# Will this change to a Trainium2 kernel pass its check?

The kernel runs 3 model parts in a row (electra, cnx2, lstm) on the 8 cores of one Trainium2 chip. It is written with Tile and Bass and kept as a source tree under src/, which a build step joins into one file. The check builds it, runs it in the instruction-level simulator with the race detector on, and compares the outputs with a reference. The source before the change passes.

## The change

~~~diff
--- a/src/cnx2/loads.py
+++ b/src/cnx2/loads.py
@@ -5,8 +5,8 @@
 from src.cnx2.config import D, HALF, KT, MT, TAPS
 class Block:
     pass
-def load(env, b):
-    w, I, add = Block(), lambda n: env.ins[f"cnx2_{n}{b}"], env.stream.add
+def load(env, b, w):
+    I, add = lambda n: env.ins[f"cnx2_{n}{b}"], env.stream.add
     w.up, w.down, w.up_tiles = [], [], []
     def up(k):
         t = env.tile(f"c_wup{b}{k}", [128, 2, HALF], BF16)
@@ -22,12 +22,11 @@
         add(partial(up, k))
     for k in range(0, MT, 4):
         add(partial(down, k))
-    return w
-def vectors(env, b, w):
+def vectors(env, b, w, queue):
     I = lambda n: env.ins[f"cnx2_{n}{b}"]
     parts = [("taps", I("taps").rearrange("j d -> (j d)"))] + [(n, I(n)) for n in ("grn", "g_a", "b_a", "b_down", "ls", "b_up")]
     w.rows = Rows(env, f"c_rows{b}", parts)
-    env.stream.load(w.rows.loads(), queue=env.nc.gpsimd)
+    env.stream.load(w.rows.loads(), queue=queue)
 def columns(env, b, w):
     w.rows.columns(env.tile(f"c_cols{b}", [128, 128], F32), plan.VECS)
     w.bl = env.tile(f"c_bl{b}", [128, KT], F32)
--- a/src/electra/loads.py
+++ b/src/electra/loads.py
@@ -1,5 +1,4 @@
 from functools import partial
-from concourse import bass
 from src.common.consts import BF16, F32
 from src.common.vecs import Rows
 from src.electra import plan
@@ -36,10 +35,6 @@
         w.wup.append(t[:])
         w.up_tiles.append(t)
         load([(t, t[:], I("w_up")[128 * k:128 * k + 128, :])])
-    pid = pool.partition_id()
-    w.xr = env.tile("e_xr", [OWN, D], BF16)
-    load([(w.xr, w.xr[0:LOW, :], I("x")[bass.ds(pid * LOW, LOW), :]), (w.xr, w.xr[LOW:OWN, :], I("x")[bass.ds(pid * HIGH + SPLIT, HIGH), :])], queue=pool)
-    env.c.per_core(env.stream, pool, pid)
     down = I("w_down").rearrange("(k p) n -> p k n", p=128)
     def down_tiles(k):
         t = env.tile(f"e_wdn{k}", [128, 4, D], BF16)
@@ -47,6 +42,17 @@
         return [(t, t[:], down[:, k:k + 4, :])]
     for k in range(0, HT, 4):
         add(partial(down_tiles, k))
+def own_rows(env, w):
+    w.xr = env.tile("e_xr", [OWN, D], BF16)
+    def routes(r):
+        pieces, at = [(w.xr[0:LOW, :], w.x[r // 4][LOW * (r % 4):LOW * (r % 4) + LOW, :])], LOW
+        row, end = SPLIT + HIGH * r, SPLIT + HIGH * (r + 1)
+        while row < end:
+            n = min(end, row // 128 * 128 + 128) - row
+            pieces.append((w.xr[at:at + n, :], w.x[row // 128][row % 128:row % 128 + n, :]))
+            row, at = row + n, at + n
+        return [(r, pieces)]
+    env.ex.send(routes, lambda r: [w.xr[:]])
 def vectors(env, w):
     nc = env.nc
     w.rows.columns(env.tile("e_cols", [128, 128], F32), plan.VECS)
--- a/src/lstm/loads.py
+++ b/src/lstm/loads.py
@@ -12,30 +12,30 @@
     cols = [bass.ds(pid * OWN + D * g, OWN) for g in range(GATES)]
     w_in = I("w_in").rearrange("(k p) n -> p k n", p=128)
     back = I("w_back").rearrange("(r n) c -> r n c", r=8)
-    head, tail = back[:, 0:A, :].rearrange("r p n -> p r n"), back[:, A:OWN, :].rearrange("r (k p) n -> k r p n", p=16)
+    head, tail = back[:, 0:A, :].rearrange("r p n -> p r n"), back[:, A:OWN, :]
     def first():
         w.h0, w.c0 = env.tile("l_start", [SEQ, D], BF16), env.tile("l_c0", [SEQ, OWN], BF16)
         return [(w.h0, w.h0[:], I("h0")[:, :]), (w.c0, w.c0[:], I("c0")[:, bass.ds(pid * OWN, OWN)])]
+    def vectors():
+        w.rows = Rows(env, "l_rows", [("b_in", I("b_in")[0:6 * 128])] + [(n, I(n)) for n in ("b_o", "b_mup", "b_mdown", "g_m", "b_m")])
+        t, bias = w.rows.t, I("b_in").rearrange("(g n) -> g n", g=GATES)
+        return [(t, t[0:4, :], bias[:, bass.ds(pid * OWN, A)]),
+                (t, t[4:6, :].rearrange("q (h c) -> q h c", h=2), bias.rearrange("(q h) n -> q h n", h=2)[:, :, bass.ds(pid * OWN + A, B)]),
+                *w.rows.loads(skip=("b_in",))]
     def tiles(n, out, k):
         t = env.tile(f"l_w{n}{k}", [128, 4, GATES, OWN], BF16)
         out += [t[:, i, :, :] for i in range(4)]
         w.tiles[n].append(t)
         if n == "b" and k >= KA:
-            return [(t, t[:, i, g, :], tail[i][:, :, c]) for i in range(4) for g, c in enumerate(cols)]
+            return [(t, t[:, :, g, :], tail[:, :, c]) for g, c in enumerate(cols)]
         return [(t, t[:, :, g, :], (w_in if n == "i" else head)[:, k:k + 4, c]) for g, c in enumerate(cols)]
+    env.c.per_core(env.stream, env.nc.sync, pid)
     add(first)
+    add(vectors)
     for n, out in (("i", w.wi), ("b", w.wb)):
         for k in range(0, KT, 4):
             add(partial(tiles, n, out, k))
     return w
-def vectors(env, w):
-    I, pool = lambda n: env.ins["lstm_" + n], env.nc.gpsimd
-    pid = pool.partition_id()
-    w.rows = Rows(env, "l_rows", [("b_in", I("b_in")[0:6 * 128])] + [(n, I(n)) for n in ("b_o", "b_mup", "b_mdown", "g_m", "b_m")])
-    t, bias = w.rows.t, I("b_in").rearrange("(g n) -> g n", g=GATES)
-    env.stream.load([(t, t[0:4, :], bias[:, bass.ds(pid * OWN, A)]),
-                     (t, t[4:6, :].rearrange("q (h c) -> q h c", h=2), bias.rearrange("(q h) n -> q h n", h=2)[:, :, bass.ds(pid * OWN + A, B)]),
-                     *w.rows.loads(skip=("b_in",))], queue=pool)
 def post(env, w):
     I, add = lambda n: env.ins["lstm_" + n], env.stream.add
     w.up, w.down = [], []
@@ -44,8 +44,7 @@
         if not tail:
             w.o = env.tile("l_wo", [128, KA, OWN], BF16), env.tile("l_wot", [128, KT - KA, OWN], BF16)
             return [(w.o[0], w.o[0][:], w_o[:, 0:A, :].rearrange("r p c -> p r c"))]
-        rest = w_o[:, A:OWN, :].rearrange("r (k p) c -> k r p c", p=16)
-        return [(w.o[1], w.o[1][:, k, :], rest[k]) for k in range(KT - KA)]
+        return [(w.o[1], w.o[1][:], w_o[:, A:OWN, :])]
     def up_tiles(k):
         t = env.tile(f"l_wup{k}", [128, 4, HOWN], BF16)
         w.up += [t[:, i, :] for i in range(4)]
--- a/src/lstm/recur.py
+++ b/src/lstm/recur.py
@@ -38,16 +38,19 @@
     def warm(self, n):
         self.env.fill.warm(n, plan.WARM)
 BEHIND = {4: [(0, "project")], 6: [(0, "norm")], 7: [(0, "up", 0), (0, "up", 1)], 8: [(0, "up", 2), (0, "down", 0)],
-          9: [(0, "down", 1), (0, "down", 2)], 10: [(1, "project")], 11: [(0, "fold")]}
-TAIL = [(2, "project"), (1, "norm"), (0, "warm", 6), (2, "norm"), (2, "up", 0), (2, "up", 1), (2, "up", 2), (2, "down", 0), (2, "down", 1), (2, "down", 2),
-        (1, "up", 0), (1, "up", 1), (1, "up", 2), (1, "down", 0), (1, "down", 1), (1, "down", 2), (0, "store"), (2, "fold"), (1, "fold"), (2, "store"), (1, "store")]
+          9: [(0, "down", 1), (0, "down", 2)], 10: [(1, "project")], 11: [(1, "norm")]}
+TAIL = [(2, "project"), (1, "up", 0), (1, "up", 1), (1, "up", 2), (1, "down", 0), (1, "down", 1), (1, "down", 2), (2, "norm"), (2, "up", 0), (2, "up", 1),
+        (2, "up", 2), (2, "down", 0), (2, "down", 1), (2, "down", 2), (0, "fold"), (1, "fold"), (0, "store"), (2, "fold"), (1, "store"), (2, "store")]
+TURNS = {0: (32, 96), 1: (96, 160), 2: (160, 224), 3: (224, 288), 4: (288, 384)}
 WARM = 3
 def first(env, w, s0):
     now = gates.Gates(env, 0)
     now.bias(w)
     now.state(w, 0, s0[:])
     return now
-def run(env, w, now, xk, cell, buf):
+def run(env, w, now, x, cell, buf):
+    xk = x.t
+    x.turn(0, SEQ)
     batches, steps = [Behind(env, w, xk, buf, b) for b in range(len(BATCHES))], Steps(env, cell)
     for i in range(STEPS):
         if i == 0:
@@ -58,6 +61,8 @@
         env.stream.go(1, begun=(steps.begun, steps.n))
         prev = buf.trail[:, :, SEQ * i:SEQ * i + SEQ]
         share(env, h, prev)
+        if i in TURNS:
+            x.turn(*TURNS[i])
         if i == 0:
             now.drive(w, xk, step=1)
         if i % 2 == 0 and i + 2 < STEPS:
--- a/src/lstm/share.py
+++ b/src/lstm/share.py
@@ -1,6 +1,6 @@
 from src.lstm.config import KA, KT
 from src.lstm.step import UP
 def share(env, h, dst):
-    env.ex.gather([(dst[:, KA:KT, :], h[UP, 1, :], "R (k p) f -> S (R p) k f", {"k": KT - KA}),
+    env.ex.gather([(dst[:, KA:KT, :], h[UP, 1, :], "R (p k) f -> S (R p) k f", {"k": KT - KA}),
                    (dst[:, 0:KA, :], h[:, 0, :], "R p f -> S p R f", {})], [dst])
 
--- a/src/lstm/start.py
+++ b/src/lstm/start.py
@@ -7,7 +7,7 @@
     hp, s0, cell = env.tile("l_startp", [SEQ, KT * 128], BF16), env.tile("l_s0", [128, KT, SEQ], BF16), env.tile("l_cell", [128, 2, SEQ], F32)
     h = w.h0[:].rearrange("s (r n) -> s r n", r=8)
     nc.gpsimd.tensor_copy(out=hp[:, 0:KA * A].rearrange("s (r p) -> s r p", p=A), in_=h[:, :, 0:A])
-    nc.gpsimd.tensor_copy(out=hp[:, KA * A:].rearrange("s (k r p) -> s k r p", r=8, p=16), in_=h[:, :, A:OWN].rearrange("s r (k p) -> s k r p", p=16))
+    nc.gpsimd.tensor_copy(out=hp[:, KA * A:].rearrange("s (k r p) -> s k r p", r=8, p=16), in_=h[:, :, A:OWN].rearrange("s r (p k) -> s k r p", p=16))
     tp = env.bank(plan.START, [128, KT, SEQ], BF16, "l_h0tp")
     transposes(nc, tp, hp[:], SEQ, KT, eye)
     nc.vector.tensor_copy(out=s0[:], in_=tp[:])
@@ -17,9 +17,9 @@
     nc.vector.tensor_copy(out=cell[:, 0, :], in_=tp[:, 0, :])
     nc.vector.tensor_copy(out=cell[B:128, 1, :], in_=tp[B:128, 1, :])
     return s0, cell
-def by_feature(env, xT):
-    xk, nc = env.tile("l_xk", [128, XT, TOKENS], BF16), env.nc
-    for lo, hi, copy in ((0, 32, nc.vector.tensor_copy), (32, 96, nc.vector.tensor_copy), (96, 192, nc.vector.tensor_copy), (192, 384, nc.gpsimd.tensor_copy)):
-        copy(out=xk[:, :, lo:hi].rearrange("p k t -> p t k"), in_=xT[:, lo:hi, :])
-    return xk
+class ByFeature:
+    def __init__(self, env, xT):
+        self.nc, self.xT, self.t = env.nc, xT, env.tile("l_xk", [128, XT, TOKENS], BF16)
+    def turn(self, lo, hi):
+        self.nc.vector.tensor_copy(out=self.t[:, :, lo:hi].rearrange("p k t -> p t k"), in_=self.xT[:, lo:hi, :])
 
--- a/src/schedule.py
+++ b/src/schedule.py
@@ -13,11 +13,14 @@
 EXP, SQRT, SIGMOID = (getattr(mybir.ActivationFunctionType, n) for n in ("Exp", "Sqrt", "Sigmoid"))
 def electra(env, w, wc, sh):
     env.fill.warm(14, e_plan.WARM)
-    mixed = mix.mix(env, w, *attend.queries(env, w))
+    queries = attend.queries(env, w)
+    e_loads.own_rows(env, w)
+    mixed = mix.mix(env, w, *queries)
     mix.to_tokens(env, mixed, sh.mixK)
+    wl = l_loads.gates(env)
     env.preload(SQRT)
     e_loads.vectors(env, w)
-    c_loads.vectors(env, 1, wc[1])
+    c_loads.vectors(env, 1, wc[1], env.nc.gpsimd)
     c_loads.columns(env, 0, wc[0])
     c_loads.diagonals(env, 0, wc[0])
     env.fill("dve", 20)
@@ -27,6 +30,7 @@
     window.fill(env, yT, sh.win)
     e_hand.collect(env, e_hand.rows(env, w, v, rn), sh.lo, sh.hi)
     env.fill.warm(14, e_plan.WARM)
+    return wl
 def block(env, b, blocks, win, x, sh):
     w = blocks[b]
     h = conv.norm(env, b, w, conv.conv(env, b, w, win))
@@ -50,15 +54,15 @@
     env.fill.warm(16, c_plan.WARM)
     win = window.next_window(env, x, sh.po[0], sh.pr[0])
     window.keep(env, x, sh.pr[0])
-    l_loads.vectors(env, wl)
+    env.c.selectors()
     x = block(env, 1, w, win, x, sh)
     window.add_own(env, x, sh.po[1])
     down.merge(env, sh.po[1], sh.pr[1], halo=False)
     s0, cell = start.start(env, wl)
     env.preload(SIGMOID)
     x2 = window.output(env, x, sh.pr[1])
-    env.stream.go()
     l_loads.post(env, wl)
+    env.stream.go(2)
     c_hand.publish(env, x2, sh.xT)
     l_loads.split(env, wl)
     return x2, s0, cell
@@ -70,16 +74,15 @@
         env.fill = Fill(env)
         env.c = Consts(nc, arena)
         env.preload(EXP)
-        we = e_loads.first(env)
+        we, wc = e_loads.first(env), [c_loads.Block() for _ in range(2)]
+        c_loads.vectors(env, 0, wc[0], nc.scalar)
         sh = Shared(env)
         with exchange.opened(tc, sh.all(), 12) as env.ex:
             e_loads.second(env, we)
-            wc = [c_loads.load(env, b) for b in range(2)]
-            c_loads.vectors(env, 0, wc[0])
+            for b in range(2):
+                c_loads.load(env, b, wc[b])
             env.stream.go(5)
-            electra(env, we, wc, sh)
-            wl = l_loads.gates(env)
-            env.c.selectors()
+            wl = electra(env, we, wc, sh)
             x2, s0, cell = cnx2(env, wc, wl, sh)
             c_hand.collect(env, c_hand.rows(env, x2), sh.y1c)
             now = recur.first(env, wl, s0)
@@ -89,5 +92,5 @@
             c_hand.store(env, sh.y1c)
         buf = recur.Buffers(env)
         with exchange.opened(tc, buf.all(), 24) as env.ex:
-            recur.run(env, wl, now, start.by_feature(env, sh.xT), cell, buf)
+            recur.run(env, wl, now, start.ByFeature(env, sh.xT), cell, buf)
 
~~~

## Review

The diff moves the by-feature copies of xT into ByFeature.turn, called inside recur.run at the steps named in TURNS. This call reads src/lstm/recur.py whole: which tokens of l_xk does each step read, and does every read come after the turn that writes those tokens?

~~~text
$ cat -n src/lstm/recur.py | sed -n '1,80p'
1	from functools import partial
2	from concourse import mybir
3	from src.common.consts import BF16, F32
4	from src.lstm import fold, gates, loads, mlp, out, plan
5	from src.lstm.share import share
6	from src.lstm.step import BANKS, Steps
7	from src.lstm.config import BATCHES, D, KT, SEQ, STEPS, T, TOKENS
8	SQRT = mybir.ActivationFunctionType.Sqrt
9	class Buffers:
10	    def __init__(self, env):
11	        n = range(len(BATCHES))
12	        self.trail = env.tile("l_trail", [128, KT, TOKENS], BF16)
13	        self.x, self.got, self.out = ([env.tile(f"l_{t}{b}", [T, D], BF16) for b in n] for t in ("x", "got", "out"))
14	        self.stats = [env.tile(f"l_xst{b}", [T, 8, 6], F32) for b in n]
15	        for t in self.out:
16	            env.nc.gpsimd.memset(t[:], 0.0)
17	    def all(self):
18	        return [t[:] for t in (self.trail, *self.x, *self.stats, *self.got, *self.out)]
19	class Behind:
20	    def __init__(self, env, w, xk, buf, b):
21	        self.env, self.w, self.xk, self.buf, self.b = env, w, xk, buf, b
22	    def project(self):
23	        out.project(self.env, self.w, self.b, self.xk, self.buf.trail, self.buf.x[self.b], self.buf.stats[self.b])
24	    def norm(self):
25	        zT = mlp.norm(self.env, self.b, self.buf.x[self.b], self.buf.stats[self.b], last=self.b == len(BATCHES) - 1)
26	        self.mlp = mlp.Mlp(self.env, self.w, self.b, zT)
27	    def up(self, m):
28	        self.mlp.up(m)
29	    def down(self, n):
30	        self.mlp.down(n)
31	        if n == 2:
32	            self.mlp.send(self.buf.got[self.b])
33	    def fold(self):
34	        y2 = fold.fold(self.env, self.w, self.b, self.buf.x[self.b], self.buf.got[self.b])
35	        fold.collect(self.env, self.b, y2, self.buf.out[self.b])
36	    def store(self):
37	        fold.store(self.env, self.b, self.buf.out[self.b])
38	    def warm(self, n):
39	        self.env.fill.warm(n, plan.WARM)
40	BEHIND = {4: [(0, "project")], 6: [(0, "norm")], 7: [(0, "up", 0), (0, "up", 1)], 8: [(0, "up", 2), (0, "down", 0)],
41	          9: [(0, "down", 1), (0, "down", 2)], 10: [(1, "project")], 11: [(0, "fold")]}
42	TAIL = [(2, "project"), (1, "norm"), (0, "warm", 6), (2, "norm"), (2, "up", 0), (2, "up", 1), (2, "up", 2), (2, "down", 0), (2, "down", 1), (2, "down", 2),
43	        (1, "up", 0), (1, "up", 1), (1, "up", 2), (1, "down", 0), (1, "down", 1), (1, "down", 2), (0, "store"), (2, "fold"), (1, "fold"), (2, "store"), (1, "store")]
44	WARM = 3
45	def first(env, w, s0):
46	    now = gates.Gates(env, 0)
47	    now.bias(w)
48	    now.state(w, 0, s0[:])
49	    return now
50	def run(env, w, now, xk, cell, buf):
51	    batches, steps = [Behind(env, w, xk, buf, b) for b in range(len(BATCHES))], Steps(env, cell)
52	    for i in range(STEPS):
53	        if i == 0:
54	            products, reads = [partial(now.drive, w, xk, (b,), step=0) for b in range(BANKS)], [*w.tiles["i"], w.wiB, xk]
55	        else:
56	            products, reads = [partial(now.state, w, i, prev, (b,)) for b in range(BANKS)], [*w.tiles["b"], w.wbB, buf.trail]
57	        h = steps.run(now.tiles, i, products, reads)
58	        env.stream.go(1, begun=(steps.begun, steps.n))
59	        prev = buf.trail[:, :, SEQ * i:SEQ * i + SEQ]
60	        share(env, h, prev)
61	        if i == 0:
62	            now.drive(w, xk, step=1)
63	        if i % 2 == 0 and i + 2 < STEPS:
64	            then = gates.Gates(env, i // 2 + 1)
65	            then.bias(w)
66	            then.drive(w, xk, (2, 0))
67	        elif i % 2 and i + 1 < STEPS:
68	            then.drive(w, xk, (1,))
69	        if i == 5:
70	            loads.fold_norm(env, w)
71	        for b, stage, *args in BEHIND.get(i, ()):
72	            getattr(batches[b], stage)(*args)
73	        if i + 1 < STEPS:
74	            if i not in BEHIND:
75	                then.warm(WARM)
76	            if i % 2:
77	                now = then
78	    env.preload(SQRT)
79	    for b, stage, *args in TAIL:
80	        getattr(batches[b], stage)(*args)
~~~

recur.py printed the calls: then.drive(w, xk, (2, 0)) runs at even i with i + 2 < STEPS and then.drive(w, xk, (1,)) at odd i with i + 1 < STEPS, so which tokens each reads is decided in Gates. From line 64, this call reads src/lstm/gates.py: which columns of xk does drive with banks (2, 0) read for Gates(1) at i = 0, where the turn has only reached token 96?

~~~text
$ cat -n src/lstm/gates.py | sed -n '1,60p'
1	from src.common.consts import F32
2	from src.lstm import plan
3	from src.lstm.config import A, KT, SEQ, XT
4	SLOTS = ((0, 1), (2, 3, 4), (5,))
5	BIAS = (4, 5, 0, 1, 2, 3)
6	def stationary(w, small, slot, k):
7	    return small[:, k, 128 * slot:128 * slot + 128] if slot < 2 else w[k][:, slot - 2, 0:A]
8	class Gates:
9	    def __init__(self, env, pair):
10	        self.env, self.pair = env, pair
11	        self.tiles = [env.bank(bank, [128, n, 2, SEQ], F32, f"l_g{pair}_{bank}") for bank, n in zip(plan.GATE_BANKS[pair % 2], (2, 3, 8))]
12	    def bias(self, w, banks=(0, 1, 2)):
13	        for b in banks:
14	            for i, c in enumerate(SLOTS[b]):
15	                lhsT, rhs = w.rows.on_partitions("b_in", BIAS[c], 2 * SEQ)
16	                self.add(self.tiles[b][:, i, :, :].rearrange("p b q -> p (b q)"), lhsT, rhs, start=i == 0)
17	    def drive(self, w, xk, banks=(0, 1, 2), step=None):
18	        which, n = (slice(0, 2), 2) if step is None else (slice(step % 2, step % 2 + 1), 1)
19	        at, done = SEQ * (2 * self.pair + which.start), []
20	        for b in banks:
21	            for i, c in enumerate(SLOTS[b]):
22	                out = self.tiles[b][:, i, which, :].rearrange("p b q -> p (b q)")
23	                done += [self.add(out, stationary(w.wi, w.wiB, c, k), xk[:, k % XT, at:at + n * SEQ]) for k in range(KT)]
24	        return done[0], done[-1]
25	    def add(self, out, lhsT, rhs, start=False):
26	        return self.env.nc.tensor.matmul(out=out, lhsT=lhsT, rhs=rhs, start=start, stop=False, skip_group_check=True)
27	    def warm(self, n):
28	        rest = self.tiles[2][:].rearrange("p s b q -> p (s b q)")[:, 2 * SEQ:]
29	        for _ in range(n):
30	            self.env.nc.tensor.matmul(out=rest, lhsT=self.env.c.eye[:], rhs=self.env.c.ones[:, 0:512 - 2 * SEQ], start=False, stop=True, skip_group_check=True)
31	    def state(self, w, step, prev, banks=(0, 1, 2)):
32	        done = [self.add(self.tiles[b][:, i, step % 2, :], stationary(w.wb, w.wbB, c, k), prev[:, k, :])
33	                for b in banks for i, c in enumerate(SLOTS[b]) for k in range(KT)]
34	        return done[0], done[-1]
~~~

gates.py line 19 starts the read at SEQ times twice the pair and line 23 takes n times SEQ columns, for XT chunks of xk; the value of SEQ was not in those lines. TURNS in the diff uses plain token numbers. This call opens the constants imported from src/lstm/config.py: what are SEQ, STEPS, XT, KT, KA, A and B?

~~~text
$ grep -rnE = src/lstm/config.py
1:STEPS, SEQ, D, HID = 12, 32, 1536, 3072
2:TOKENS, X = STEPS * SEQ, 768
3:KT, XT = D // 128, X // 128
4:OWN, HOWN = D // 8, HID // 8
5:HT = HOWN // 128
6:EPS = 1e-5
7:EIGHT = ("core_a", "core_b", "hbm")
8:SPEC = {"lstm_w_o": (None, EIGHT), "lstm_b_o": (EIGHT,), "lstm_w_mup": (None, EIGHT), "lstm_b_mup": (EIGHT,), "lstm_w_mdown": (EIGHT, None)}
9:GATES = 4
10:A, B = 128, 64
11:KA = 8
12:BATCHES = ((0, 4), (4, 8), (8, 12))
13:T = 128
~~~

config.py gives SEQ 32 and STEPS 12. At i = 0 Gates(1).drive reads xk tokens 32*2 = 64 to 64 + 2*32 = 128, while the two turns cover 0 to 32 and 32 to 96; tokens 96 to 128 lack a writer before it. Where in lib/ is a read of unwritten or released memory detected?

~~~text
$ grep -rnE '[Uu]ninit|unwritten|never written|before (it is |being )?writ|without .*writ|read.before.write|stale' lib/concourse
(library or docs, not printed)
~~~

The unwritten-read question stays with lib/. Beside it stands placement: what lay in the bytes of l_xk before. From the name l_xk in the diff, this call asks where src/ places l_xk and the tiles l_trail, e_xr and l_rows, and who else is named with them.

~~~text
$ grep -rnE 'l_xk|l_trail|e_xr|l_rows|c_rows|l_start' src
src/electra/plan.py:10:    Slot("e_xr", 1024, "load", "proj"), Slot("e_wo", 4096, "load", "proj"),
src/electra/loads.py:40:    w.xr = env.tile("e_xr", [OWN, D], BF16)
src/cnx2/plan.py:8:        Slot(f"c_rows{_b}", 256, "load", f"up{_b}"),
src/cnx2/loads.py:29:    w.rows = Rows(env, f"c_rows{b}", parts)
src/lstm/recur.py:12:        self.trail = env.tile("l_trail", [128, KT, TOKENS], BF16)
src/lstm/start.py:7:    hp, s0, cell = env.tile("l_startp", [SEQ, KT * 128], BF16), env.tile("l_s0", [128, KT, SEQ], BF16), env.tile("l_cell", [128, 2, SEQ], F32)
src/lstm/start.py:21:    xk, nc = env.tile("l_xk", [128, XT, TOKENS], BF16), env.nc
src/lstm/plan.py:5:    Slot("l_rows", 256, "conv0", "tail"), Slot("l_cols", 512, "conv0", "tail"),
src/lstm/plan.py:6:    Slot("l_start", 3072, "conv0", "pass"), Slot("l_startp", 3072, "conv0", "pass"), Slot("l_c0", 384, "conv0", "pass"),
src/lstm/plan.py:11:    Slot("l_xk", 4608, "pass", "tail"), Slot("l_trail", 9216, "pass", "tail"),
src/lstm/loads.py:17:        w.h0, w.c0 = env.tile("l_start", [SEQ, D], BF16), env.tile("l_c0", [SEQ, OWN], BF16)
src/lstm/loads.py:34:    w.rows = Rows(env, "l_rows", [("b_in", I("b_in")[0:6 * 128])] + [(n, I(n)) for n in ("b_o", "b_mup", "b_mdown", "g_m", "b_m")])
~~~

The lib/ lines show check_uninitialized_reads in lib/concourse/timeline_sim.py near 176 and 287, and start.py 21 places l_xk by the slot in src/lstm/plan.py 11, life from pass to tail. This call reads that plan: do the lives of l_rows, l_start and the gate weights match their loads, and which banks do the gate pairs use?

~~~text
$ cat -n src/lstm/plan.py | sed -n '1,50p'
1	from src.common.arena import Slot
2	from src.lstm.config import BATCHES
3	SLOTS = [
4	    *(Slot(f"l_w{n}{k}", 6144, "conv0", "recur") for n in "ib" for k in (0, 4, 8)), Slot("l_wiB", 6144, "up1", "recur"), Slot("l_wbB", 6144, "up1", "recur"),
5	    Slot("l_rows", 256, "conv0", "tail"), Slot("l_cols", 512, "conv0", "tail"),
6	    Slot("l_start", 3072, "conv0", "pass"), Slot("l_startp", 3072, "conv0", "pass"), Slot("l_c0", 384, "conv0", "pass"),
7	    Slot("l_s0", 768, "conv0", "recur"), Slot("l_cell", 256, "conv0", "recur"),
8	    Slot("l_wo", 3072, "pass", "tail"), Slot("l_wot", 1536, "pass", "tail"), *(Slot(f"l_wup{k}", 3072, "pass", "tail") for k in (0, 4, 8)), *(Slot(f"l_wdn{k}", 3072, "pass", "tail") for k in range(3)),
9	    Slot("l_wg", 9216, "up1", "tail"), Slot("l_bg", 64, "up1", "tail"),
10	    Slot("l_selv", 4608, "pass", "pass"), Slot("l_sel", 2304, "pass", "tail"),
11	    Slot("l_xk", 4608, "pass", "tail"), Slot("l_trail", 9216, "pass", "tail"),
12	    *(Slot(f"l_a{i}", 768, "recur", "recur") for i in range(2)), *(Slot(f"l_t{i}", 1024, "recur", "recur") for i in range(2)),
13	    *(Slot(f"l_h{i}", 128, "recur", "recur") for i in range(2)),
14	]
15	for _b in range(len(BATCHES)):
16	    SLOTS += [Slot(f"l_x{_b}", 3072, "pass", "tail"), Slot(f"l_xst{_b}", 192, "pass", "tail"), Slot(f"l_got{_b}", 3072, "pass", "tail"),
17	              Slot(f"l_out{_b}", 3072, "pass", "tail")]
18	for _b in range(2):
19	    SLOTS += [Slot(f"l_xo{_b}", 384, "recur", "tail"), Slot(f"l_xos{_b}", 64, "recur", "tail"), Slot(f"l_n{_b}", 64, "recur", "tail"),
20	              Slot(f"l_z{_b}", 3072, "recur", "tail"), Slot(f"l_zT{_b}", 3072, "recur", "tail"), Slot(f"l_hid{_b}", 768, "recur", "tail"),
21	              Slot(f"l_part{_b}", 3072, "recur", "tail"), Slot(f"l_y{_b}", 3072, "recur", "tail")]
22	GATE_BANKS = ((0, 1, 2), (3, 4, 5))
23	POST = ((6, 7), (6, 7), (2, 3))
24	LAST, WARM = (1, 4, 5), 0
25	START, VECS = 6, 7
~~~

The plan states lives by phase name. From Slot and the name conv0 in the result of the grep, this call asks where src/ defines the phase order and Slot, and where the arena and stream functions are defined.

~~~text
$ grep -rnE 'PHASES|class |Slot =|def (go|add|load|per_core|selectors|tile|bank|send)\b' src
src/electra/proj.py:7:class Project:
src/electra/proj.py:13:    def add(self, lhs, w, tiles):
src/electra/mix.py:9:class Mix:
src/electra/mix.py:53:class Shifted:
src/electra/loads.py:8:class Weights:
src/cnx2/loads.py:6:class Block:
src/cnx2/loads.py:8:def load(env, b):
src/common/mm.py:4:class Chain:
src/common/arena.py:6:class Slot:
src/common/arena.py:30:class Arena:
src/common/arena.py:36:    def tile(self, name, shape, dtype):
src/common/arena.py:40:    def bank(self, bank, shape, dtype, name):
src/common/vecs.py:2:class Rows:
src/common/stream.py:5:class Stream:
src/common/stream.py:10:    def load(self, loads, queue=None):
src/common/stream.py:28:    def add(self, group):
src/common/stream.py:30:    def go(self, groups=1000, after=None, begun=None):
src/common/consts.py:24:class Consts:
src/common/consts.py:38:    def per_core(self, stream, queue, pid):
src/common/consts.py:43:    def selectors(self):
src/common/env.py:4:class Env:
src/common/env.py:16:    def tile(self, name, shape, dtype):
src/common/env.py:18:    def bank(self, bank, shape, dtype, name):
src/common/fill.py:3:class Fill:
src/common/fill.py:6:    def add(self, queue, piece):
src/common/exchange.py:15:class Exchange:
src/common/exchange.py:31:    def send(self, routes, acquire):
src/common/pipeline.py:4:class Piece:
src/common/pipeline.py:8:class Pipeline:
src/common/norms.py:4:class RowNorm:
src/shared.py:4:class Shared:
src/lstm/gates.py:8:class Gates:
src/lstm/gates.py:25:    def add(self, out, lhsT, rhs, start=False):
src/lstm/recur.py:9:class Buffers:
src/lstm/recur.py:19:class Behind:
src/lstm/step.py:7:class Steps:
src/lstm/mlp.py:19:class Mlp:
src/lstm/mlp.py:25:    def tile(self, m):
src/lstm/mlp.py:37:    def send(self, dst):
src/lstm/loads.py:7:class Weights:
(43 lines in all)
~~~

The plan gives l_rows and the gate weights l_w{n}{k} lives from conv0, and l_xk from pass to tail. From the list, this call reads src/common/arena.py: how are offsets and phases set, and what does tile do when bytes were held by another tensor?

~~~text
$ cat -n src/common/arena.py | sed -n '1,60p'
1	from dataclasses import dataclass
2	STAGES = ("load", "attend", "mix", "proj", "ffn", "hand", "conv0", "up0", "down0", "conv1", "up1", "down1", "pass", "recur", "tail", "end")
3	ALIGN, LIMIT = 64, 208 * 1024
4	BANK = 2048
5	@dataclass(frozen=True)
6	class Slot:
7	    name: str
8	    nbytes: int
9	    first: str
10	    last: str
11	    @property
12	    def life(self):
13	        return STAGES.index(self.first), STAGES.index(self.last)
14	def place(slots):
15	    placed, where = [], {}
16	    for s in slots:
17	        assert s.name not in where, f"two slots {s.name}"
18	        a, b = s.life
19	        size = -(-s.nbytes // ALIGN) * ALIGN
20	        busy = sorted((o, o + n) for o, n, (x, y) in placed if x <= b and a <= y)
21	        at = 0
22	        for lo, hi in busy:
23	            if at + size <= lo:
24	                break
25	            at = max(at, hi)
26	        assert at + size <= LIMIT, f"{s.name}: no room for {size} bytes from {s.first} to {s.last}"
27	        placed.append((at, size, (a, b)))
28	        where[s.name] = at
29	    return where
30	class Arena:
31	    def __init__(self, sbuf, psum, slots):
32	        self.sbuf, self.psum = sbuf, psum
33	        self.slots = {s.name: s for s in slots}
34	        self.where = place(slots)
35	        self.n_banks = 0
36	    def tile(self, name, shape, dtype):
37	        n = nbytes(shape, dtype)
38	        assert n <= self.slots[name].nbytes, f"{name}: {n} bytes in a slot of {self.slots[name].nbytes}"
39	        return self.sbuf.tile(list(shape), dtype, name=name, tag=name, offset=self.where[name])
40	    def bank(self, bank, shape, dtype, name):
41	        assert nbytes(shape, dtype) + bank * BANK <= 8 * BANK, name
42	        self.n_banks += 1
43	        return self.psum.tile(list(shape), dtype, name=name, tag=f"{name}_{self.n_banks}", offset=bank * BANK)
44	def nbytes(shape, dtype):
45	    n = 2 if "16" in str(dtype) else 4
46	    for d in shape[1:]:
47	        n *= d
48	    return n
~~~

Arena is being opened for placement. The diff also changes the queue of loads and the count of go, so order on a queue is a second hazard. From the list, this call reads src/common/stream.py: when are added groups allocated and issued, and on which queue, and what does go wait for?

~~~text
$ cat -n src/common/stream.py | sed -n '1,60p'
1	from collections import deque
2	from concourse import mybir
3	RING = 16
4	WAIT = mybir.DependencyInfo(mybir.DependencyClass.Sync, mybir.DependencyReason.DATA)
5	class Stream:
6	    def __init__(self, tc):
7	        self.tc, self.n = tc, 0
8	        self.ring = [tc.alloc_semaphore(f"stream{i}") for i in range(RING)]
9	        self.queue, self.after, self.begun = deque(), None, None
10	    def load(self, loads, queue=None):
11	        tc = self.tc
12	        queue = queue or tc.nc.sync
13	        if queue is tc.nc.gpsimd:
14	            sem = tc.alloc_semaphore(f"stream_pool{self.n}")
15	        else:
16	            sem = self.ring[self.n % RING]
17	        self.n += 1
18	        tiles = list({id(t): t for t, _, _ in loads}.values())
19	        with tc.tile_critical(name=f"stream{self.n}", done={(sem, 16 * len(loads)): tiles}):
20	            if self.after is not None and queue is tc.nc.sync:
21	                tc.add_manual_dep(tc.active_crit_inst, self.after.ins.name, WAIT, reason="the stream stands still until here")
22	                self.after = None
23	            if self.begun is not None:
24	                queue.wait_ge(*self.begun)
25	                self.begun = None
26	            for _, dst, src in loads:
27	                queue.dma_start(out=dst, in_=src).then_inc(sem, 16)
28	    def add(self, group):
29	        self.queue.append(group)
30	    def go(self, groups=1000, after=None, begun=None):
31	        if not self.queue:
32	            return
33	        self.after, self.begun = after, begun
34	        for _ in range(min(groups, len(self.queue))):
35	            self.load(self.queue.popleft()())
~~~

Arena and Stream are being opened. The timeline simulator has an uninitialized-read switch, seen at line 176 of lib/concourse/timeline_sim.py, which may bear on the read of columns 96 to 128. This call reads lines 280 to 320: does the flag reach the core simulator, and what does it do?

~~~text
$ cat -n lib/concourse/timeline_sim.py | sed -n '280,320p'
(library or docs, not printed)
~~~

stream.py 16 shows that a load on a queue other than gpsimd takes ring semaphore n % 16, so the new scalar load of c_rows0 shares the ring; its hazard is open. For the l_xk read, this call asks in lib/: is memory of a released or new tile marked uninitialised?

~~~text
$ grep -rnE 'uninitiali[sz]ed|poison|mark_undef|another tensor|released tile|invalidate_mem' lib/concourse/bass_interp.py
(library or docs, not printed)
~~~

The marking question is being asked of bass_interp.py. The ring semaphore hazard needs the other side: from nc.scalar in the schedule hunk and queue= in stream.py 10, this call asks which loads in src/ use a queue other than sync, and which ones go through the stream ring.

~~~text
$ grep -rnE 'stream\.(load|go|add)|queue=|nc\.scalar[,)]|load\(\[' src
src/electra/proj.py:31:    env.stream.go(STREAM, after=p.first)
src/electra/ffn.py:18:    groups = [(partial(products, h, m0, m1), [Piece(nc.scalar, partial(nc.scalar.activation, out=hid[:, m0:m1, :], in_=h[:], func=GELU))])
src/electra/ffn.py:20:    Pipeline(env.tc, "e_up", [nc.scalar]).run(groups, [(nc.scalar, [hid, *banks])], [*w.up_tiles, w.rows.t, env.c.eye, x1T])
src/electra/loads.py:11:    w, I, nc, load = Weights(), lambda n: env.ins["electra_" + n], env.nc, env.stream.load
src/electra/loads.py:19:    load([(w.wqk, w.wqk[:, :, E * j:E * j + E], proj(f"w_{n}")) for j, n in enumerate("qk")], queue=nc.scalar)
src/electra/loads.py:20:    load([(w.first, w.first[0:1, 0:E], row("b_q")), (w.first, w.first[0:1, E:2 * E], row("b_k")), (w.first, w.first[1:2, 0:E], row("b_v"))], queue=nc.scalar)
src/electra/loads.py:22:        load([x[a]])
src/electra/loads.py:23:    load([(w.wv, w.wv[:], proj("w_v"))], queue=nc.scalar)
src/electra/loads.py:26:    I, add, load, pool = lambda n: env.ins["electra_" + n], env.stream.add, env.stream.load, env.nc.gpsimd
src/electra/loads.py:30:    load([(wo, wo[:, k, :], by_k[k]) for k in range(KT)])
src/electra/loads.py:32:    load(w.rows.loads(), queue=pool)
src/electra/loads.py:38:        load([(t, t[:], I("w_up")[128 * k:128 * k + 128, :])])
src/electra/loads.py:41:    load([(w.xr, w.xr[0:LOW, :], I("x")[bass.ds(pid * LOW, LOW), :]), (w.xr, w.xr[LOW:OWN, :], I("x")[bass.ds(pid * HIGH + SPLIT, HIGH), :])], queue=pool)
src/cnx2/grn.py:14:    env.stream.go(STREAM[b], after=arrived)
src/cnx2/conv.py:18:    env.stream.go(STREAM[b], after=first)
src/cnx2/up.py:23:        return [Piece(nc.scalar, partial(nc.scalar.activation, out=hid[:, s, :], in_=banks[g][:], func=GELU)),
src/cnx2/up.py:26:    pipe = Pipeline(env.tc, f"c{b}_up", [nc.scalar, nc.vector])
src/cnx2/up.py:27:    pipe.run([(partial(products, g), behind(g)) for g in range(MT // GROUP)], [(nc.scalar, banks), (nc.vector, [hid, ss, squares])],
src/cnx2/loads.py:9:    w, I, add = Block(), lambda n: env.ins[f"cnx2_{n}{b}"], env.stream.add
src/cnx2/loads.py:30:    env.stream.load(w.rows.loads(), queue=env.nc.gpsimd)
src/schedule.py:60:    env.stream.go()
src/schedule.py:79:            env.stream.go(5)
src/common/stream.py:10:    def load(self, loads, queue=None):
src/common/consts.py:41:        stream.load([(self.core, self.core[:], table[bass.ds(pid, 1), :, :].rearrange("o p c -> (o p) c"))], queue=queue)
src/lstm/recur.py:58:        env.stream.go(1, begun=(steps.begun, steps.n))
src/lstm/step.py:26:        act, pe, dve = self.env.nc.scalar, self.pe, self.dve
src/lstm/loads.py:10:    w, pid, I, add = Weights(), env.nc.sync.partition_id(), lambda n: env.ins["lstm_" + n], env.stream.add
src/lstm/loads.py:36:    env.stream.load([(t, t[0:4, :], bias[:, bass.ds(pid * OWN, A)]),
src/lstm/loads.py:38:                     *w.rows.loads(skip=("b_in",))], queue=pool)
src/lstm/loads.py:40:    I, add = lambda n: env.ins["lstm_" + n], env.stream.add
~~~

The last grep showed electra/loads.py 19, 20 and 23 already use nc.scalar on the stream ring; it did not show the completion order of the reuse, so that hazard stays open. The bass_interp.py lines showed allocation poison, and nothing on released tiles. The l_xk gap is proved in recur.py, gates.py and config.py: does the check class it as a bad read?

## Verdict

1. The change replaces the four copies that filled l_xk in full (tokens 0 to 384) before recur.run by turn(0, SEQ) ahead of the loop and one turn per step from TURNS. It also moves loads to other queues and earlier points, and permutes the tail features.
2. Before, program order put each write of l_xk ahead of its reads. Now it must hold step by step.
3. config.py 1 gives SEQ = 32. At i = 0 the turns so far cover 0 to 32 and 32 to 96. recur.py 64-66 then builds Gates(1) and drives banks 2 and 0. gates.py 18-23 reads from 32 * (2 * 1 + 0) = 64 for 2 * 32 columns, to 128. The turn (96, 160) comes only at i = 1. Columns 96 to 128 have no writer in program order before these PE reads.
4. The slot of l_xk begins at pass (lstm/plan.py 11) and arena.py 14-29 reuses bytes of ended lives, so the columns hold nothing or an older tensor's bytes. This is the weightiest risk and it fires as a bad read. How the simulator reports it was not read; NaN or wrong values would be the likely alternatives.
5. Open: ring semaphore reuse with the c_rows0 load on nc.scalar (stream.py 16; electra/loads.py 19-23 uses that queue too), the gate loads against slots from conv0, own_rows routes, and the TAIL order. Each is weighed below point 3.

Forecast: bad read.

## The check

~~~text
tile_stack_electra_cnx2_lstm.py: 42 modules, 1473 lines
E   concourse.bass_interp.WorkerFailure: Worker process crashed during simulation: 2 (exit code 1), 3 (exit code 1), 4 (exit code 1), 5 (exit code 1), 6 (exit code 1), 8 (exit code 1)
E   Worker 2 raised RuntimeError: Attempt to read data for sbuf tensor l_xk_3314 (id: 143) accessed memory that's potentially conflicting with
E     - c_wdn04_727 (debug: Some(OpDebugInfo(OpDebugInfoData { op_name: None, tensorizer_id: None, filename: Some("tile_stack_electra_cnx2_lstm.py"), lineno: Some(81), bass_funcname: Some("common_arena__Arena.tile"), kernel_name: Some("test_tile_stack_electra_cnx2_lstm:timed_kernel"), 
E    [len(self.mem_ids) = 212]
E   caused by RuntimeError: in instruction I-3515: OpDebugInfo(OpDebugInfoData { op_name: None, tensorizer_id: None, filename: Some("tile_stack_electra_cnx2_lstm.py"), lineno: Some(1210), bass_funcname: Some("lstm_gates__Gates.add"), kernel_name: Some("test_tile_stack_electra_cnx2_lstm:timed_kernel"), 
E   (The other workers' errors are in this exception's `raised`, and on stderr.)
1 failed
~~~

## Finding the cause

The run confirmed a bad read: worker 2 reads l_xk from Gates.add while the bytes were last written as c_wdn04. That matches the gap in tokens 96 to 128 found in TURNS. This call is to find out whether moving the border of the first two turns from 96 to 128 lets the kernel pass.

The message names a read of l_xk by a matmul from lstm_gates Gates.add, on bytes last written as c_wdn04, a cnx2 weight tile. TURNS in src/lstm/recur.py, a line of the change, turns tokens 32 to 96 at i = 0 and 96 to 160 at i = 1. Still at i = 0, then.drive(w, xk, (2, 0)) of Gates(1) runs; gates.py lines 18-23 give it both steps of the pair, from 32 * 2 = 64 for 2 * 32 columns, so to 128. Columns 96 to 128 have no writer ahead of that read in program order. The even steps after it are covered: i = 2 reads to 192 with 224 turned, i = 4 reads to 256 with 384 turned. Letting the turn at i = 0 reach 128 closes the gap.

~~~diff
--- a/src/lstm/recur.py
+++ b/src/lstm/recur.py
@@ -41,7 +41,7 @@
           9: [(0, "down", 1), (0, "down", 2)], 10: [(1, "project")], 11: [(1, "norm")]}
 TAIL = [(2, "project"), (1, "up", 0), (1, "up", 1), (1, "up", 2), (1, "down", 0), (1, "down", 1), (1, "down", 2), (2, "norm"), (2, "up", 0), (2, "up", 1),
         (2, "up", 2), (2, "down", 0), (2, "down", 1), (2, "down", 2), (0, "fold"), (1, "fold"), (0, "store"), (2, "fold"), (1, "store"), (2, "store")]
-TURNS = {0: (32, 96), 1: (96, 160), 2: (160, 224), 3: (224, 288), 4: (288, 384)}
+TURNS = {0: (32, 128), 1: (128, 160), 2: (160, 224), 3: (224, 288), 4: (288, 384)}
 WARM = 3
 def first(env, w, s0):
     now = gates.Gates(env, 0)
~~~

The matmuls of Gates(1) at i = 0 will find columns 64 to 128 of l_xk written, and the message on l_xk should be gone. The kernel will likely pass; the ring semaphore order, the own_rows routes and the new order of features were not closed by lines that were read and could still show a fault.

~~~text
tile_stack_electra_cnx2_lstm.py: 42 modules, 1473 lines
Relative error of output 0 in the simulator: 2.967e-03
Relative error of output 1 in the simulator: 4.986e-03
Relative error of output 2 in the simulator: 6.097e-03
1 passed
~~~

## Why

The change replaced the four copies that filled l_xk before recur.run with turns: tokens 0 to 32 ahead of the loop, the rest over steps 0 to 4. At i = 0, src/lstm/recur.py had turned tokens 0 to 96 when it called then.drive for Gates(1). By src/lstm/gates.py lines 18-23, with SEQ = 32, Gates(1) reads tokens 64 to 128, and 96 to 128 were turned only at i = 1. The check stopped at a matmul from Gates.add reading l_xk, with c_wdn04 named as conflicting. Moving only the border between those two turns from 96 to 128 made the kernel pass. In these runs, the kernel failed where a drive came before the copy of some l_xk tokens it read, and passed where those copies came first in program order.

Read before the verdict: src/lstm/recur.py:1-80, src/lstm/gates.py:1-60, src/lstm/plan.py:1-50, src/common/arena.py:1-60, src/common/stream.py:1-60, lib/concourse/timeline_sim.py:280-320.
